# Will this change to a Trainium2 kernel pass its check?

The kernel runs 3 model parts in a row (gptneo, difft, gpt2xl) on the 8 cores of one Trainium2 chip. It is written with Tile and Bass and kept as a source tree under src/, which a build step joins into one file. The check builds it, runs it in the instruction-level simulator with the race detector on, and compares the outputs with a reference. The source before the change passes.

## The change

~~~diff
--- a/src/common/norm.py
+++ b/src/common/norm.py
@@ -17,11 +17,11 @@
     k1 = full + bool(rest) if k1 is None else k1
     return [(128, slice(k0, min(k1, full)))] + ([(rest, slice(full, full + 1))] if rest and k1 > full else [])
 def rsqrt_of(ctx, sums, count, eps, n):
-    v = ctx.small.tile([128, n], F32, name="var", tag="var")
+    v = ctx.small.tile([128, n], F32, name="var", tag="var", bufs=2)
     ctx.nc.vector.tensor_scalar(out=v[:], in0=sums, scalar1=1.0 / count, scalar2=eps, op0=ALU.mult, op1=ALU.add)
     return rsqrt(ctx, v[:])
 def mean_of(ctx, x16, count, n, plus=None):
-    mean = ctx.small.tile([128, n], F32, name="mean", tag="mean")
+    mean = ctx.small.tile([128, n], F32, name="mean", tag="mean", bufs=2)
     sums = column_sums(ctx, x16, count, n)
     if plus is None:
         ctx.nc.vector.tensor_scalar_mul(out=mean[:], in0=sums, scalar1=1.0 / count)
@@ -53,7 +53,7 @@
         out.send(piece)
 def mean_f32(ctx, out, x, count, n):
     nc = ctx.nc
-    total = ctx.small.tile([128, n], F32, name="block_sum", tag="block_sum")
+    total = ctx.small.tile([128, n], F32, name="block_sum", tag="block_sum", bufs=2)
     nc.vector.tensor_reduce(out=total[:], in_=x.rearrange("p k n -> p n k"), axis=AXIS.X, op=ALU.add)
     bank = ctx.mm("st")[:, 0:n]
     nc.tensor.matmul(bank, lhsT=ctx.arena["c.ones"][:], rhs=total[:], start=True, stop=True)
--- a/src/common/rsqrt.py
+++ b/src/common/rsqrt.py
@@ -4,8 +4,8 @@
 STEPS = ((0.703952253, 0.703952253 * 2.38924456), (0.5, 1.5))
 def rsqrt(ctx, v, name="rsqrt"):
     nc, (p, n) = ctx.nc, v.shape
-    y = ctx.small.tile([128, n], F32, name=name, tag=name)[0:p, :]
-    t = ctx.small.tile([128, n], F32, name=name + "_t", tag=name + "_t")[0:p, :]
+    y = ctx.small.tile([128, n], F32, name=name, tag=name, bufs=2)[0:p, :]
+    t = ctx.small.tile([128, n], F32, name=name + "_t", tag=name + "_t", bufs=2)[0:p, :]
     bits = t.bitcast(mybir.dt.int32)
     nc.vector.tensor_scalar(out=bits, in0=v.bitcast(mybir.dt.int32), scalar1=1, scalar2=None, op0=ALU.logical_shift_right)
     nc.vector.tensor_scalar(out=y.bitcast(mybir.dt.int32), in0=bits, scalar1=-1, scalar2=MAGIC, op0=ALU.mult, op1=ALU.add)
--- a/src/difft/attn.py
+++ b/src/difft/attn.py
@@ -2,7 +2,7 @@
 from src.common.norm import rsqrt_of
 from src.common.softmax import add_mask, exp_rows, pipeline
 from src.common.transpose import turn
-from src.common.types import ACTF, ALU, BF16, F32
+from src.common.types import ACTF, ALU, BF16
 from src.difft.config import CHUNKS, E, EPS, OUT_SCALE, VE, tokens
 def attention(ctx, c):
     nc, a = ctx.nc, ctx.arena
@@ -29,7 +29,7 @@
         keys, m = u[1] + 1, ctx.mm()[:, 0:VE]
         for j in range(keys):
             nc.tensor.matmul(m, lhsT=turned[u][:, j, :], rhs=v[:, j, :], start=j == 0, stop=j == keys - 1)
-        sq, total = ctx.work.tile([128, VE], F32, name="mix_sq", tag="mix_sq"), ctx.tiny("mix_ss")
+        sq, total = ctx.work.tile([128, VE], BF16, name="mix_sq", tag="mix_sq", bufs=1), ctx.tiny("mix_ss")
         nc.scalar.activation(out=sq[:], in_=m, func=ACTF.Square, accum_out=total[:])
         r = rsqrt_of(ctx, total[:], VE, EPS, 1)
         nc.vector.tensor_scalar_mul(out=r, in0=r, scalar1=OUT_SCALE)
--- a/src/difft/config.py
+++ b/src/difft/config.py
@@ -9,8 +9,8 @@
     return OWN * len(CHUNKS[c])
 def first_slot(c):
     return OWN if c == "a" else 0
-_AT = {"a": dict(rd0="d.fa", h01="g.db", o1="d.fa", dn1="d.qb", mid1="d.fa", h0="g.ub", qkv="g.ub", att="g.db", o="g.db", mid="g.db", up="d.fa", dn="d.fa", fin="d.qb", out="d.ab"),
-       "b": dict(rd0="d.ub", h01="d.qb", o1="x.a", dn1="x.f", mid1="d.ub", h0="d.fa", qkv="d.qb", att="d.ab", o="d.ab", mid="x.a", up="d.ub", dn="d.db", fin="x.f", out="end")}
+_AT = {"a": dict(rd0="d.fa", h01="g.db", o1="d.fa", dn1="d.qb", mid1="d.fa", h0="g.ub", qkv="g.ub", att="g.db", o="g.db", mid="g.db", up="d.fa", dn="d.fa", fin="d.qb", out="d.ub", out1="d.db"),
+       "b": dict(rd0="d.ub", h01="d.qb", o1="x.a", dn1="x.f", mid1="d.ub", h0="d.fa", qkv="d.qb", att="d.ab", o="d.ab", mid="x.a", up="d.ub", dn="d.db", fin="x.f", out="end", out1="end")}
 def _per_chunk(name, size, first, last):
     return {f"d.{name}.{c}": (size(c), _AT[c].get(first, first), _AT[c].get(last, last)) for c in CHUNKS}
 BUFFERS = {
@@ -41,7 +41,7 @@
     **_per_chunk("sd", lambda c: KD * tokens(c) * 2, "rd0", "dn1"),
     **_per_chunk("rd", lambda c: KD * tokens(c) * 2, "rd0", "fin"),
     **_per_chunk("y", lambda c: KD * slots(c) * 2, "fin", "end"),
-    **_per_chunk("nat", lambda c: D * 2, "fin", "out"),
+    **_per_chunk("nat", lambda c: D * 2, "out", "out1"),
 }
 EXCHANGES = {}
 for _c in CHUNKS:
--- a/src/difft/ffn.py
+++ b/src/difft/ffn.py
@@ -9,7 +9,7 @@
     def done(m, bank):
         f, is_up = m
         if not is_up:
-            gates[f] = ctx.work.tile([128, 512], F32, name="silu", tag="silu")
+            gates[f] = ctx.work.tile([128, 384], F32, name="silu", tag="silu")
             ctx.nc.scalar.activation(out=gates[f][:, 0:n], in_=bank, func=ACTF.Silu)
         else:
             ctx.nc.vector.tensor_tensor(out=hid[:, f, :], in0=bank, in1=gates[f][:, 0:n], op=ALU.mult)
--- a/src/difft/qkv.py
+++ b/src/difft/qkv.py
@@ -8,8 +8,8 @@
     view = bank.rearrange("p (h two a) -> p h two a", h=4, two=2)
     cos = trig[:, 0, g, :].unsqueeze(1).unsqueeze(1).broadcast_to([128, 4, 2, 48])
     sin = trig[:, 1, g, :].unsqueeze(1).broadcast_to([128, 4, 48])
-    by_cos = ctx.work.tile([128, 4, 2, 48], F32, name="by_cos", tag="by_cos")
-    by_sin = ctx.work.tile([128, 4, 2, 48], F32, name="by_sin", tag="by_sin")
+    by_cos = ctx.work.tile([128, 4, 2, 48], F32, name="by_cos", tag="by_cos", bufs=1)
+    by_sin = ctx.work.tile([128, 4, 2, 48], F32, name="by_sin", tag="by_sin", bufs=1)
     out = ctx.work.tile([128, 4, 2, 48], BF16, name="turned", tag="turned")
     nc.vector.tensor_tensor(out=by_cos[:], in0=view, in1=cos, op=ALU.mult)
     nc.vector.tensor_tensor(out=by_sin[:, :, 0, :], in0=view[:, :, 1, :], in1=sin, op=ALU.mult)
--- a/src/gpt2xl/config.py
+++ b/src/gpt2xl/config.py
@@ -14,10 +14,10 @@
     "x.cols": (91 * 4, "g.qa", "end"),
     "x.cols.rows": (256, "load", "g.qa"),
     "x.mask": (4, "load", "x.a"),
-    "x.raw": (RAW * STAGE * 512, "g.db", "d.ab"),
-    "x.kT": (2 * B * PITCH * 2, "d.fa", "x.a"),
+    "x.raw": (RAW * STAGE * 512, "g.ob", "g.ob"),
+    "x.kT": (2 * B * PITCH * 2, "g.ob", "x.a"),
     "x.v": (B * 256 * 2, "d.ab", "x.a"),
-    "x.qz": (6 * ZPITCH * 2, "d.fa", "x.a"),
+    "x.qz": (6 * ZPITCH * 2, "d.ab", "x.a"),
     "x.x3": (SLOTS * 2, "d.qb", "x.a"),
     "x.hs": (SLOTS * 2, "d.qb", "x.a"),
     "x.h": (8 * SLOTS * 2, "d.qb", "x.a"),
--- a/src/gpt2xl/load.py
+++ b/src/gpt2xl/load.py
@@ -37,18 +37,17 @@
     for n, raw in enumerate(ctx.x_raw):
         _past(ctx, raw, "gpt2xl_k_past", n * STAGE)
 def keys(ctx):
-    nc, arena = ctx.nc, ctx.arena
-    kT = arena.new("x.kT", [128, 2, B, PITCH], BF16)
-    nc.gpsimd.memset(arena.new("x.qz", [128, 2, 3, ZPITCH], BF16)[:], 0.0)
+    kT = ctx.arena.new("x.kT", [128, 2, B, PITCH], BF16)
     for n, b in enumerate(range(0, B, STAGE)):
         raw = ctx.x_raw[n % RAW]
         for pair in range(2):
             bank = turn(ctx, [raw[:, j, 2 * pair : 2 * pair + 2, :].rearrange("p h e -> p (h e)") for j in range(STAGE)], 128, 128)
-            evac(ctx, kT[:, pair, b : b + STAGE, 0:PAST], bank)
+            evac(ctx, kT[:, pair, b : b + STAGE, 0:PAST], bank, on="act")
             if pair and b + RAW * STAGE < B:
                 _past(ctx, raw, "gpt2xl_k_past", b + RAW * STAGE)
             yield True
 def values(ctx):
+    ctx.nc.gpsimd.memset(ctx.arena.new("x.qz", [128, 2, 3, ZPITCH], BF16)[:], 0.0)
     ctx.xv = []
     for b in range(0, B, STAGE):
         ctx.xv.append(ctx.arena.piece("x.v", b * 512, [128, STAGE, 4, 64], BF16))
--- a/src/gptneo/config.py
+++ b/src/gptneo/config.py
@@ -7,8 +7,8 @@
     return 128 * len(CHUNKS[c])
 def slots(c):
     return OWN * len(CHUNKS[c])
-_AT = {"a": dict(o1="g.ob", dn1="g.ub", qkv="g.qa", att="g.qb", o="g.qb", mid="g.ob", up="g.fa", dn="g.fa", fin="g.ub", next="g.db", d_mid="g.db"),
-       "b": dict(o1="g.fa", dn1="d.fa", qkv="g.qb", att="g.ob", o="g.ob", mid="g.fa", up="g.ub", dn="g.db", fin="d.fa", next="d.qb", d_mid="x.a")}
+_AT = {"a": dict(sum="g.fa", o1="g.ob", dn1="g.ub", qkv="g.qa", att="g.qb", o="g.qb", mid="g.ob", up="g.fa", dn="g.fa", fin="g.ub", out="d.ub", out1="d.db"),
+       "b": dict(sum="g.db", o1="g.fa", dn1="d.fa", qkv="g.qb", att="g.ob", o="g.ob", mid="g.fa", up="g.ub", dn="g.db", fin="d.fa", out="d.ub", out1="d.db")}
 def _per_chunk(name, size, first, last):
     return {f"g.{name}.{c}": (size(c), _AT[c].get(first, first), _AT[c].get(last, last)) for c in CHUNKS}
 BUFFERS = {
@@ -41,8 +41,8 @@
     **_per_chunk("hid", lambda c: KF * tokens(c) * 2, "up", "dn"),
     **_per_chunk("sd", lambda c: KD * tokens(c) * 2, "dn", "dn1"),
     **_per_chunk("rd", lambda c: KD * tokens(c) * 2, "dn", "fin"),
-    **_per_chunk("y", lambda c: KD * slots(c) * 2, "fin", "d_mid"),
-    **_per_chunk("nat", lambda c: D * 2, "fin", "next"),
+    **_per_chunk("y", lambda c: KD * slots(c) * 2, "sum", "out"),
+    **_per_chunk("nat", lambda c: D * 2, "out", "out1"),
 }
 EXCHANGES = {}
 for _c in CHUNKS:
--- a/src/gptneo/finish.py
+++ b/src/gptneo/finish.py
@@ -3,13 +3,14 @@
 from src.common.types import BF16
 from src.difft import config as difft
 from src.gptneo.config import CHUNKS, D, KD, OWN, slots
+def sums(ctx, c):
+    yield from ctx.ex[f"g.d.{c}"].sums(ctx.arena.new(f"g.y.{c}", [128, KD, slots(c)], BF16))
 def finish(ctx, c):
-    a, nc, n = ctx.arena, ctx.nc, slots(c)
-    y = a.new(f"g.y.{c}", [128, KD, n], BF16)
+    a, nc, y = ctx.arena, ctx.nc, ctx.arena[f"g.y.{c}"]
     first, m = difft.first_slot(c), difft.slots(c)
-    yield from ctx.ex[f"g.d.{c}"].sums(y)
     nc.vector.tensor_add(out=y[:], in0=y[:], in1=a[f"g.x1.{c}"][:])
     yield from norm(ctx, ctx.ex[f"d.h0.{c}"], y[:, 0 : difft.KD, first : first + m], difft.D, m, difft.EPS, ctx.d("g_a"))
-    yield True
-    yield from output.own_tokens(ctx, 0, y, D, CHUNKS[c], OWN, a.new(f"g.nat.{c}", [n, D], BF16))
+def out(ctx, c):
+    a = ctx.arena
+    yield from output.own_tokens(ctx, 0, a[f"g.y.{c}"], D, CHUNKS[c], OWN, a.new(f"g.nat.{c}", [slots(c), D], BF16))
 
--- a/src/schedule.py
+++ b/src/schedule.py
@@ -28,33 +28,32 @@
 def g_qb(c):
     weave(g_qkv.qkv(c, "b"), (chain(g_attn.attention(c, "a"), g_oproj.project(c, "a")), 1, 1))
 def g_ob(c):
-    weave(g_attn.attention(c, "b"), (g_oproj.middle(c, "a"), 3, 1.5))
+    x_load.first_keys(c)
+    weave(g_attn.attention(c, "b"), (x_load.keys(c), 2, 0.7), (g_oproj.middle(c, "a"), 3, 1.5))
     run(g_oproj.project(c, "b"))
 def g_fa(c):
-    weave(chain(g_ffn.up(c, "a"), g_ffn.down(c, "a")), (g_oproj.middle(c, "b"), 6, 2.5))
+    weave(chain(g_ffn.up(c, "a"), g_ffn.down(c, "a")), (g_oproj.middle(c, "b"), 6, 2.5), (g_finish.sums(c, "a"), 23, 4))
 def g_ub(c):
     d_load.weights1(c)
-    weave(g_ffn.up(c, "b"), (g_finish.finish(c, "a"), 2, 1), (d_qkv.qkv(c, "a"), 11, 1.5))
+    weave(g_ffn.up(c, "b"), (g_finish.finish(c, "a"), 4, 1), (d_qkv.qkv(c, "a"), 11, 1.5))
 def g_db(c):
     d_load.weights2(c)
-    x_load.first_keys(c)
-    weave(g_ffn.down(c, "b"), (chain(d_attn.attention(c, "a"), d_oproj.project(c, "a")), 1, 1.2), (d_oproj.middle(c, "a"), 13, 1))
+    weave(g_ffn.down(c, "b"), (chain(d_attn.attention(c, "a"), d_oproj.project(c, "a")), 1, 1.2), (g_finish.sums(c, "b"), 7, 4), (d_oproj.middle(c, "a"), 14, 1))
 def d_fa(c):
-    keys = c.keys = x_load.keys(c)
-    weave(chain(part(keys, 6), d_ffn.up(c, "a"), d_ffn.down(c, "a")), (g_finish.finish(c, "b"), 1, 1.5))
+    weave(chain(d_ffn.up(c, "a"), d_ffn.down(c, "a")), (g_finish.finish(c, "b"), 1, 3))
 def d_qb(c):
-    weave(d_qkv.qkv(c, "b"), (chain(d_finish.finish(c, "a"), x_qkv.first_norm(c), d_finish.out(c, "a")), 3, 1.5))
+    weave(d_qkv.qkv(c, "b"), (chain(d_finish.finish(c, "a"), x_qkv.first_norm(c)), 5, 1.5))
 def d_ab(c):
     x_load.weights1(c)
     x_load.values(c)
-    weave(d_attn.attention(c, "b"), (c.keys, 1, 1))
+    weave(d_attn.attention(c, "b"), (x_qkv.qkv(c), 1, 0.6))
     run(d_oproj.project(c, "b"))
 def x_a(c):
-    weave(chain(x_qkv.qkv(c), x_attn.attention(c), x_oproj.project(c)), (d_oproj.middle(c, "b"), 9, 3))
+    weave(chain(x_attn.attention(c), x_oproj.project(c)), (d_oproj.middle(c, "b"), 4, 3))
 def d_ub(c):
     x_load.weights2(c)
     x_load.weights3(c)
-    weave(d_ffn.up(c, "b"), (x_oproj.middle(c), 3, 2))
+    weave(d_ffn.up(c, "b"), (x_oproj.middle(c), 3, 2), (chain(g_finish.out(c, "a"), g_finish.out(c, "b"), d_finish.out(c, "a")), 2, 0.7))
 def d_db(c):
     run(d_ffn.down(c, "b"))
 def x_f(c):
~~~

## Review

The diff moves the lifetimes of x.raw, x.kT and x.qz in src/gpt2xl/config.py and moves x_qkv.qkv into phase d.ab in src/schedule.py. Starting from that hunk: which buffers of this file does x_qkv.qkv likely fill, and from which phase to which do their entries live?

~~~text
$ cat -n src/gpt2xl/config.py | sed -n '1,60p'
1	B, D, E, PAST, HID, QKV = 48, 1600, 64, 128, 800, 256
2	KD, KF = -(-D // 128), -(-HID // 128)
3	EPS, SCALE = 1e-5, 0.125
4	KEYS, PITCH = PAST + 1, PAST + 2
5	GROUP, ZPITCH = 16, 16 * 34
6	STAGE, RAW = 8, 2
7	OWN, OWNERS = 8, 6
8	SLOTS = KD * OWN
9	BUFFERS = {
10	    "x.wqkv": (KD * 3 * QKV * 2, "d.ab", "x.a"),
11	    "x.wo": (2 * D * 2, "d.ab", "x.a"),
12	    "x.wup": (KD * HID * 2, "d.ub", "x.f"),
13	    "x.wdn": (KF * D * 2, "d.ub", "x.f"),
14	    "x.cols": (91 * 4, "g.qa", "end"),
15	    "x.cols.rows": (256, "load", "g.qa"),
16	    "x.mask": (4, "load", "x.a"),
17	    "x.raw": (RAW * STAGE * 512, "g.db", "d.ab"),
18	    "x.kT": (2 * B * PITCH * 2, "d.fa", "x.a"),
19	    "x.v": (B * 256 * 2, "d.ab", "x.a"),
20	    "x.qz": (6 * ZPITCH * 2, "d.fa", "x.a"),
21	    "x.x3": (SLOTS * 2, "d.qb", "x.a"),
22	    "x.hs": (SLOTS * 2, "d.qb", "x.a"),
23	    "x.h": (8 * SLOTS * 2, "d.qb", "x.a"),
24	    "x.x3b": (SLOTS * 4, "d.qb", "d.ub"),
25	    "x.mean": (OWN * 4, "d.qb", "d.ub"),
26	    "x.qT": (2 * B * 4, "x.a", "x.a"),
27	    "x.vT": (2 * B * 4, "x.a", "x.a"),
28	    "x.mixT": (2 * B * 2, "x.a", "x.a"),
29	    "x.so": (8 * SLOTS * 2, "x.a", "d.ub"),
30	    "x.ro": (8 * SLOTS * 2, "x.a", "d.ub"),
31	    "x.yo": (SLOTS * 2, "d.ub", "d.ub"),
32	    "x.x1": (SLOTS * 4, "d.ub", "end"),
33	    "x.hs2": (SLOTS * 2, "d.ub", "x.f"),
34	    "x.h2": (8 * SLOTS * 2, "d.ub", "x.f"),
35	    "x.hid": (KF * B * 2, "x.f", "x.f"),
36	    "x.sd": (8 * SLOTS * 2, "d.db", "end"),
37	    "x.rd": (8 * SLOTS * 2, "d.db", "end"),
38	    "x.y": (SLOTS * 2, "end", "end"),
39	    "x.rows": (D * 2, "end", "end"),
40	    "x.all": (8 * D * 2, "end", "end"),
41	}
42	EXCHANGES = {
43	    "x.h0": ("tokens", "x.hs", "x.h", KD, OWN, 1),
44	    "x.o": ("sums", "x.so", "x.ro", KD, OWN, 1),
45	    "x.h1": ("tokens", "x.hs2", "x.h2", KD, OWN, 1),
46	    "x.d": ("sums", "x.sd", "x.rd", KD, OWN, 1),
47	}
48	_ALL = ("core_a", "core_b", "hbm")
49	SHARDS = {"gpt2xl_w_up": (None, _ALL), "gpt2xl_b_up": (_ALL,), "gpt2xl_w_down": (_ALL, None)}
~~~

Lines 26 and 27 give x.qT and x.vT the lifetime x.a to x.a, which the diff leaves, while it moves x_qkv.qkv from x_a to d_ab. Candidate hazard one: a tile written in d.ab before its lifetime opens. Does src/gpt2xl/qkv.py create x.qT and x.vT inside qkv, and what does it write first?

~~~text
$ cat -n src/gpt2xl/qkv.py | sed -n '1,60p'
1	from src.common.matmul import weights_still
2	from src.common.norm import blocks, mean_f32, mean_of, norm, spread
3	from src.common.types import ALU, BF16, F32
4	from src.gpt2xl.config import B, D, EPS, GROUP, KD, OWN, OWNERS, PAST, QKV, SCALE
5	def first_norm(ctx):
6	    a, nc, n = ctx.arena, ctx.nc, OWN
7	    x3, h = a.new("x.x3", [128, KD, n], BF16), ctx.ex["x.h0"]
8	    nc.gpsimd.memset(x3[:, KD - 1, :], 0.0)
9	    nc.gpsimd.memset(h.own(0)[:, KD - 1, :], 0.0)
10	    odd = a["d.y.a"][:].rearrange("p k (j two) -> p k j two", two=2)[:, :, :, 1]
11	    nc.vector.tensor_copy(out=x3[:, 0:12, :], in_=odd)
12	    nc.vector.tensor_copy(out=x3[0:64, 12, :], in_=odd[0:64, 0, :])
13	    yield from norm(ctx, h, x3, D, n, EPS, ctx.x("g_a"), ctx.x("b_a"), mean_of(ctx, x3, D, n))
14	    yield True
15	    x3b = a.new("x.x3b", [128, KD, n], F32)
16	    nc.vector.tensor_tensor(out=x3b[:], in0=x3[:], in1=spread(ctx.x("b_o"), n), op=ALU.add)
17	    mean_f32(ctx, a.new("x.mean", [128, n], F32)[:], x3b[:], D, n)
18	def sequences(gathered):
19	    rows = dict(blocks(D))
20	    return lambda k: gathered(k)[0 : rows[k], 0:OWNERS, :]
21	def qkv(ctx):
22	    a, nc = ctx.arena, ctx.nc
23	    qT, vT = a.new("x.qT", [128, 2, B], F32), a.new("x.vT", [128, 2, B], F32)
24	    kT, qz = a["x.kT"], a["x.qz"]
25	    def done(m, bank):
26	        what, pair = m
27	        bias = ctx.x(f"b_{what}", pair)
28	        if what == "q":
29	            nc.vector.tensor_scalar(out=qT[:, pair, :], in0=bank, scalar1=bias, scalar2=SCALE, op0=ALU.add, op1=ALU.mult)
30	            for half in range(2):
31	                spots = qz[64 * half : 64 * half + 64, pair, :, :].rearrange("p g (i w) -> p g i w", w=34)[:, :, :, half]
32	                nc.vector.tensor_copy(out=spots, in_=qT[64 * half : 64 * half + 64, pair, :].rearrange("p (g i) -> p g i", i=GROUP))
33	        elif what == "k":
34	            nc.vector.tensor_scalar(out=kT[:, pair, :, PAST], in0=bank, scalar1=bias, scalar2=None, op0=ALU.add)
35	        else:
36	            nc.vector.tensor_scalar(out=vT[:, pair, :], in0=bank, scalar1=bias, scalar2=None, op0=ALU.add)
37	    def weight(k, m):
38	        col = "qkv".index(m[0]) * QKV + m[1] * 128
39	        return ctx.xw["qkv"](k)[:, col : col + 128]
40	    yield from weights_still(ctx, [((what, pair), 128) for what in "qkv" for pair in range(2)], range(KD), weight, sequences(ctx.ex["x.h0"]), B, done)
~~~

Which places in the whole of src/ define how a lifetime is turned into addresses, namely where BUFFERS, the arena class and the order of phases appear?

~~~text
$ grep -rnE 'BUFFERS|class Arena|PHASES|def (new|piece|place|enter|phase)' src
src/main.py:13:    buffers = {**gptneo.BUFFERS, **difft.BUFFERS, **gpt2xl.BUFFERS, **{n: (size, "load", last) for n, size in consts.BUFFERS.items()}}
src/gptneo/config.py:14:BUFFERS = {
src/schedule.py:64:PHASES = [
src/schedule.py:81:ORDER = [name for name, _, _ in PHASES]
src/schedule.py:84:        for _, exchanges, phase in PHASES:
src/common/arena.py:29:class Arena:
src/common/arena.py:33:    def new(self, name, shape, dtype):
src/common/arena.py:41:    def piece(self, name, at, shape, dtype):
src/common/consts.py:17:BUFFERS = {"c.ident": 256, "c.causal": 256, "c.far": 256, "c.ones": 512, "c.ones16": 256}
src/difft/config.py:16:BUFFERS = {
src/build.py:181:    def place(name):
src/gpt2xl/config.py:9:BUFFERS = {
~~~

Yes: qkv creates x.qT and x.vT on line 23 and writes them on lines 29 and 36, now in d.ab, while lines 26-27 of the config open them at x.a. The grep showed Arena at src/common/arena.py:29 and new at 33. How does new turn lifetimes into addresses?

~~~text
$ cat -n src/common/arena.py | sed -n '1,60p'
1	import random
2	from src.common.types import size_of
3	LINE = 64
4	def _place(names, spans):
5	    placed, offsets = [], {}
6	    for name in names:
7	        size, lo, hi = spans[name]
8	        spot = 0
9	        for start, end in sorted((o, o + n) for o, n, a, b in placed if a <= hi and lo <= b):
10	            if spot + size <= start:
11	                break
12	            spot = max(spot, end)
13	        placed.append((spot, size, lo, hi))
14	        offsets[name] = spot
15	    return offsets, max(o + n for o, n, _, _ in placed)
16	def pack(buffers, order, tries=60):
17	    at, spans = {s: n for n, s in enumerate(order)}, {}
18	    for name, (size, first, last) in buffers.items():
19	        spans[name] = (-(-size // LINE) * LINE, at[first], at[last])
20	        assert at[first] <= at[last], name
21	    need = max(sum(n for n, lo, hi in spans.values() if lo <= s <= hi) for s in range(len(order)))
22	    draw, names = random.Random(1), sorted(spans, key=lambda b: (-spans[b][0], b))
23	    best = _place(names, spans)
24	    for _ in range(tries):
25	        if best[1] > need:
26	            noise = {b: spans[b][0] * (spans[b][2] - spans[b][1] + 1) ** draw.uniform(0, 1) * draw.uniform(0.5, 1.5) for b in names}
27	            best = min(best, _place(sorted(names, key=lambda b: -noise[b]), spans), key=lambda r: r[1])
28	    return best
29	class Arena:
30	    def __init__(self, pool, buffers, order):
31	        self.pool, self.buffers, self.tiles = pool, buffers, {}
32	        self.offsets, self.used = pack(buffers, order)
33	    def new(self, name, shape, dtype):
34	        free = size_of(dtype)
35	        for n in shape[1:]:
36	            free *= n
37	        assert free <= self.buffers[name][0], (name, free, self.buffers[name])
38	        assert name not in self.tiles, name
39	        self.tiles[name] = self.pool.tile(list(shape), dtype, name=name.replace(".", "_"), offset=self.offsets[name])
40	        return self.tiles[name]
41	    def piece(self, name, at, shape, dtype):
42	        free = size_of(dtype)
43	        for n in shape[1:]:
44	            free *= n
45	        assert at + free <= self.buffers[name][0], (name, at, free)
46	        key = f"{name}.{at}"
47	        self.tiles[key] = self.pool.tile(list(shape), dtype, name=key.replace(".", "_"), offset=self.offsets[name] + at)
48	        return self.tiles[key]
49	    def __getitem__(self, name):
50	        return self.tiles[name]
~~~

Lines 9 and 39 show that only entries with overlapping phase spans are kept apart, and new passes a fixed offset to pool.tile. Hazard one now: x.qT and x.vT may be placed over entries that end at d.ab. From the diff's hunk in src/difft/config.py: which entries are live in d.ab but end before x.a?

~~~text
$ cat -n src/difft/config.py | sed -n '1,60p'
1	T, D, HID, E, VE = 512, 1536, 512, 96, 192
2	KD, KF = D // 128, HID // 128
3	EPS, SCALE, OUT_SCALE, LAM0 = 1e-5, 0.102062073, 0.4, 0.6
4	CHUNKS = {"a": (0,), "b": (1, 2, 3)}
5	OWN = 16
6	def tokens(c):
7	    return 128 * len(CHUNKS[c])
8	def slots(c):
9	    return OWN * len(CHUNKS[c])
10	def first_slot(c):
11	    return OWN if c == "a" else 0
12	_AT = {"a": dict(rd0="d.fa", h01="g.db", o1="d.fa", dn1="d.qb", mid1="d.fa", h0="g.ub", qkv="g.ub", att="g.db", o="g.db", mid="g.db", up="d.fa", dn="d.fa", fin="d.qb", out="d.ab"),
13	       "b": dict(rd0="d.ub", h01="d.qb", o1="x.a", dn1="x.f", mid1="d.ub", h0="d.fa", qkv="d.qb", att="d.ab", o="d.ab", mid="x.a", up="d.ub", dn="d.db", fin="x.f", out="end")}
14	def _per_chunk(name, size, first, last):
15	    return {f"d.{name}.{c}": (size(c), _AT[c].get(first, first), _AT[c].get(last, last)) for c in CHUNKS}
16	BUFFERS = {
17	    "d.wqkv": (KD * 576 * 2, "g.ub", "d.qb"),
18	    "d.wo": (2 * D * 2, "g.ub", "d.ab"),
19	    "d.wgu": (KD * 2 * HID * 2, "g.db", "d.ub"),
20	    "d.wdn": (KF * D * 2, "g.db", "d.db"),
21	    "d.cols": (24 * 4, "g.qa", "x.a"),
22	    "d.cols.rows": (256, "load", "g.qa"),
23	    "d.raw": (768 + 384, "load", "g.qa"),
24	    "d.trig": (4 * 2 * 48 * 2, "load", "d.qb"),
25	    "d.gh": (VE * 4, "g.qa", "d.ab"),
26	    "d.cut": (4, "g.qa", "d.ab"),
27	    "d.kT": (2 * T * 2, "g.ub", "d.ab"),
28	    "d.v": (4 * VE * 2, "g.ub", "d.ab"),
29	    **_per_chunk("h0s", lambda c: KD * slots(c) * 2, "h0", "h01"),
30	    **_per_chunk("h0", lambda c: KD * tokens(c) * 2, "h0", "qkv"),
31	    **_per_chunk("h0n", lambda c: KD * tokens(c) * 2, "qkv", "qkv"),
32	    **_per_chunk("qT", lambda c: 2 * tokens(c) * 2, "qkv", "att"),
33	    **_per_chunk("mixT", lambda c: 2 * tokens(c) * 2, "att", "o"),
34	    **_per_chunk("so", lambda c: KD * tokens(c) * 2, "o", "o1"),
35	    **_per_chunk("ro", lambda c: KD * tokens(c) * 2, "o", "mid"),
36	    **_per_chunk("yo", lambda c: KD * slots(c) * 2, "mid", "mid"),
37	    **_per_chunk("x1", lambda c: KD * slots(c) * 4, "mid", "fin"),
38	    **_per_chunk("hs", lambda c: KD * slots(c) * 2, "mid", "mid1"),
39	    **_per_chunk("hag", lambda c: KD * tokens(c) * 2, "mid", "up"),
40	    **_per_chunk("hid", lambda c: KF * tokens(c) * 2, "up", "dn"),
41	    **_per_chunk("sd", lambda c: KD * tokens(c) * 2, "rd0", "dn1"),
42	    **_per_chunk("rd", lambda c: KD * tokens(c) * 2, "rd0", "fin"),
43	    **_per_chunk("y", lambda c: KD * slots(c) * 2, "fin", "end"),
44	    **_per_chunk("nat", lambda c: D * 2, "fin", "out"),
45	}
46	EXCHANGES = {}
47	for _c in CHUNKS:
48	    EXCHANGES[f"d.h0.{_c}"] = ("tokens", f"d.h0s.{_c}", f"d.h0.{_c}", KD, slots(_c), 2)
49	    EXCHANGES[f"d.o.{_c}"] = ("sums", f"d.so.{_c}", f"d.ro.{_c}", KD, slots(_c), 2)
50	    EXCHANGES[f"d.h1.{_c}"] = ("tokens", f"d.hs.{_c}", f"d.hag.{_c}", KD, slots(_c), 2)
51	    EXCHANGES[f"d.d.{_c}"] = ("sums", f"d.sd.{_c}", f"d.rd.{_c}", KD, slots(_c), 2)
52	_ALL = ("core_a", "core_b", "hbm")
53	SHARDS = {
54	    **{f"difft_w_{n}": (None, _ALL) for n in ("q", "k", "v", "mgate", "mup")},
55	    "difft_w_o": (_ALL, None),
56	    "difft_w_mdown": (_ALL, None),
57	}
~~~

Entries ending at d.ab include d.wo, d.gh, d.cut, d.kT and d.v on lines 18 and 25-28, plus d.qT.b and d.mixT.b; arena lines 9-15 may share any with x.qT and x.vT. How does pool.tile in the library treat a fixed offset that overlaps a tile still in use?

~~~text
$ grep -rnE 'offset.*(overlap|tile|alloc)|overlap|release.*(tile|slot|overlap)|deadlock' lib/concourse
(library or docs, not printed)
~~~

The library matches left open how a fixed offset is treated. From the offset argument on src/common/arena.py:39: do the docs state whether such a tile waits for earlier holders, and what a later access to an earlier holder then meets?

~~~text
$ grep -rnE 'offset=|fixed offset|released|slot.*(wait|free)|stale|older tile|earlier tile' docs
(library or docs, not printed)
~~~

The grep pointed to 02-tile.md lines 48-66 and 206 in the docs: line 48 covers tiles placed by offset and their waits for earlier holders, and line 206, on manual_schedule, says that the compile stops where one instruction requires a slot that nothing but a later one on its own engine gives back. What do lines 46-66 say of late users of a holder?

~~~text
$ cat -n docs/trainium-docs/programming-models/02-tile.md | sed -n '44,68p'
(library or docs, not printed)
~~~

Line 48 has the first write to a tile placed by offset wait for the last use of tiles written before it on the same bytes, so d.wo, if it lies under x.qT and is used later, would block x.qT. The grep put PHASES at src/schedule.py:64. What is the order of phases, and does d_ab run the project of chunk b after the weave?

~~~text
$ cat -n src/schedule.py | sed -n '40,100p'
40	    x_load.first_keys(c)
41	    weave(g_ffn.down(c, "b"), (chain(d_attn.attention(c, "a"), d_oproj.project(c, "a")), 1, 1.2), (d_oproj.middle(c, "a"), 13, 1))
42	def d_fa(c):
43	    keys = c.keys = x_load.keys(c)
44	    weave(chain(part(keys, 6), d_ffn.up(c, "a"), d_ffn.down(c, "a")), (g_finish.finish(c, "b"), 1, 1.5))
45	def d_qb(c):
46	    weave(d_qkv.qkv(c, "b"), (chain(d_finish.finish(c, "a"), x_qkv.first_norm(c), d_finish.out(c, "a")), 3, 1.5))
47	def d_ab(c):
48	    x_load.weights1(c)
49	    x_load.values(c)
50	    weave(d_attn.attention(c, "b"), (c.keys, 1, 1))
51	    run(d_oproj.project(c, "b"))
52	def x_a(c):
53	    weave(chain(x_qkv.qkv(c), x_attn.attention(c), x_oproj.project(c)), (d_oproj.middle(c, "b"), 9, 3))
54	def d_ub(c):
55	    x_load.weights2(c)
56	    x_load.weights3(c)
57	    weave(d_ffn.up(c, "b"), (x_oproj.middle(c), 3, 2))
58	def d_db(c):
59	    run(d_ffn.down(c, "b"))
60	def x_f(c):
61	    weave(chain(x_ffn.up(c), x_ffn.down(c)), (d_finish.finish(c, "b"), 8, 4))
62	def end(c):
63	    run(d_finish.out(c, "b"), x_ffn.finish(c))
64	PHASES = [
65	    ("load", ("g.h0.a", "g.h0.b"), lambda c: start(c)),
66	    ("g.qa", (), lambda c: g_qa(c)),
67	    ("g.qb", ("g.o.a",), lambda c: g_qb(c)),
68	    ("g.ob", ("g.h1.a", "g.o.b"), lambda c: g_ob(c)),
69	    ("g.fa", ("g.h1.b", "g.d.a"), lambda c: g_fa(c)),
70	    ("g.ub", ("d.h0.a",), lambda c: g_ub(c)),
71	    ("g.db", ("g.d.b", "d.o.a", "d.h1.a"), lambda c: g_db(c)),
72	    ("d.fa", ("d.h0.b", "d.d.a"), lambda c: d_fa(c)),
73	    ("d.qb", ("x.h0",), lambda c: d_qb(c)),
74	    ("d.ab", ("d.o.b",), lambda c: d_ab(c)),
75	    ("x.a", ("d.h1.b", "x.o"), lambda c: x_a(c)),
76	    ("d.ub", ("x.h1", "d.d.b"), lambda c: d_ub(c)),
77	    ("d.db", ("x.d",), lambda c: d_db(c)),
78	    ("x.f", (), lambda c: x_f(c)),
79	    ("end", (), lambda c: end(c)),
80	]
81	ORDER = [name for name, _, _ in PHASES]
82	def trace(ctx):
83	    with ctx.tc.manual_schedule():
84	        for _, exchanges, phase in PHASES:
85	            for name in exchanges:
86	                open_exchange(ctx, name)
87	            phase(ctx)
88	            ctx.mesh.next_phase()
89	        ctx.mesh.close()
~~~

Yes: line 51 runs d_oproj.project for chunk b after the weave of d_ab that will hold x_qkv.qkv, and line 83 sets manual_schedule. The diff's hunk in src/gptneo/config.py changes further entries. Do any g entries end at d.ab?

~~~text
$ cat -n src/gptneo/config.py | sed -n '1,60p'
1	T, D, HEADS, E, HID = 640, 2048, 2, 128, 1024
2	KD, KF = D // 128, HID // 128
3	EPS, SCALE = 1e-5, 0.0884
4	CHUNKS = {"a": (0, 1), "b": (2, 3, 4)}
5	OWN = 16
6	def tokens(c):
7	    return 128 * len(CHUNKS[c])
8	def slots(c):
9	    return OWN * len(CHUNKS[c])
10	_AT = {"a": dict(o1="g.ob", dn1="g.ub", qkv="g.qa", att="g.qb", o="g.qb", mid="g.ob", up="g.fa", dn="g.fa", fin="g.ub", next="g.db", d_mid="g.db"),
11	       "b": dict(o1="g.fa", dn1="d.fa", qkv="g.qb", att="g.ob", o="g.ob", mid="g.fa", up="g.ub", dn="g.db", fin="d.fa", next="d.qb", d_mid="x.a")}
12	def _per_chunk(name, size, first, last):
13	    return {f"g.{name}.{c}": (size(c), _AT[c].get(first, first), _AT[c].get(last, last)) for c in CHUNKS}
14	BUFFERS = {
15	    "g.wq": (KD * HEADS * E * 2, "load", "g.qb"),
16	    "g.wk": (KD * HEADS * E * 2, "load", "g.qb"),
17	    "g.wv": (KD * HEADS * E * 2, "load", "g.qb"),
18	    "g.wo": (HEADS * D * 2, "load", "g.ob"),
19	    "g.wup": (KD * HID * 2, "load", "g.ub"),
20	    "g.wdn": (KF * D * 2, "load", "g.db"),
21	    "g.cols1": (32 * 4, "load", "load"),
22	    "g.cols1.rows": (256, "load", "load"),
23	    "g.cols.rows": (256, "load", "g.qa"),
24	    "g.cols": (72 * 4, "g.qa", "d.fa"),
25	    "g.kT": (HEADS * T * 2, "g.qa", "g.ob"),
26	    "g.v": (5 * HEADS * E * 2, "g.qa", "g.ob"),
27	    "g.xT": (KD * 80 * 4, "g.qa", "g.fa"),
28	    "g.xmean": (80 * 4, "g.qa", "g.fa"),
29	    "g.own": (D * 2, "load", "g.qa"),
30	    "g.xn": (D * 2, "load", "g.qa"),
31	    **_per_chunk("h0s", lambda c: KD * slots(c) * 2, "load", "g.qb"),
32	    **_per_chunk("h0", lambda c: KD * tokens(c) * 2, "load", "qkv"),
33	    **_per_chunk("qT", lambda c: HEADS * tokens(c) * 2, "qkv", "att"),
34	    **_per_chunk("mixT", lambda c: HEADS * tokens(c) * 2, "att", "o"),
35	    **_per_chunk("so", lambda c: KD * tokens(c) * 2, "o", "o1"),
36	    **_per_chunk("ro", lambda c: KD * tokens(c) * 2, "o", "mid"),
37	    **_per_chunk("yo", lambda c: KD * slots(c) * 2, "mid", "mid"),
38	    **_per_chunk("x1", lambda c: KD * slots(c) * 4, "mid", "fin"),
39	    **_per_chunk("hs", lambda c: KD * slots(c) * 2, "mid", "up"),
40	    **_per_chunk("hag", lambda c: KD * tokens(c) * 2, "mid", "up"),
41	    **_per_chunk("hid", lambda c: KF * tokens(c) * 2, "up", "dn"),
42	    **_per_chunk("sd", lambda c: KD * tokens(c) * 2, "dn", "dn1"),
43	    **_per_chunk("rd", lambda c: KD * tokens(c) * 2, "dn", "fin"),
44	    **_per_chunk("y", lambda c: KD * slots(c) * 2, "fin", "d_mid"),
45	    **_per_chunk("nat", lambda c: D * 2, "fin", "next"),
46	}
47	EXCHANGES = {}
48	for _c in CHUNKS:
49	    EXCHANGES[f"g.h0.{_c}"] = ("tokens", f"g.h0s.{_c}", f"g.h0.{_c}", KD, slots(_c), 2)
50	    EXCHANGES[f"g.o.{_c}"] = ("sums", f"g.so.{_c}", f"g.ro.{_c}", KD, slots(_c), 2)
51	    EXCHANGES[f"g.h1.{_c}"] = ("tokens", f"g.hs.{_c}", f"g.hag.{_c}", KD, slots(_c), 2)
52	    EXCHANGES[f"g.d.{_c}"] = ("sums", f"g.sd.{_c}", f"g.rd.{_c}", KD, slots(_c), 4)
53	_ALL = ("core_a", "core_b", "hbm")
54	SHARDS = {
55	    **{f"gptneo_w_{n}": (None, _ALL) for n in ("q", "k", "v", "up")},
56	    "gptneo_w_o": (_ALL, None),
57	    "gptneo_w_down": (_ALL, None),
58	    "gptneo_b_up": (_ALL,),
59	}
~~~

No g entry on lines 10-45 or in the diff ends at d.ab, so the candidates stay d.wo, d.gh, d.cut, d.kT, d.v, d.qT.b and d.mixT.b. Each has to be used after x.qT is first written to close a cycle. Which lines of src/difft create and use these names?

~~~text
$ grep -rnE '"d\.(wo|kT|v|gh|cut)"|d\.(qT|mixT)\.|dw\[|piece\(' src/difft
src/difft/config.py:18:    "d.wo": (2 * D * 2, "g.ub", "d.ab"),
src/difft/config.py:25:    "d.gh": (VE * 4, "g.qa", "d.ab"),
src/difft/config.py:26:    "d.cut": (4, "g.qa", "d.ab"),
src/difft/config.py:27:    "d.kT": (2 * T * 2, "g.ub", "d.ab"),
src/difft/config.py:28:    "d.v": (4 * VE * 2, "g.ub", "d.ab"),
src/difft/attn.py:9:    kT, v, qT = a["d.kT"], a["d.v"], a[f"d.qT.{c}"]
src/difft/attn.py:10:    mixT = a.new(f"d.mixT.{c}", [E, 2, tokens(c)], BF16)
src/difft/attn.py:21:        nc.vector.tensor_scalar(out=e1, in0=e1, scalar1=inv1, scalar2=a["d.cut"][:], op0=ALU.mult, op1=ALU.mult)
src/difft/attn.py:37:        nc.vector.scalar_tensor_tensor(out=mixed[u][:].rearrange("p h e -> p (h e)"), in0=m, scalar=r, in1=a["d.gh"][:], op0=ALU.mult, op1=ALU.mult)
src/difft/ffn.py:17:    yield from weights_still(ctx, order, range(KD), lambda k, m: ctx.dw["gu"](k)[:, m[1] * HID + m[0] * 128 : m[1] * HID + (m[0] + 1) * 128], ctx.ex[f"d.h1.{c}"], n, done, lead=3, pieces=2)
src/difft/ffn.py:24:    yield from weights_still(ctx, [(d, 128) for d in range(KD)], range(KF), lambda k, d: ctx.dw["dn"](k)[:, d * 128 : (d + 1) * 128], lambda k: hid[:, k, :], n, done)
src/difft/load.py:10:    w["o"] = Panels(ctx, "d.wo", VE, D, 2, BF16, part=E)
src/difft/load.py:24:    lam, raw = arena.piece("d.raw", 0, [128, 4, 96], BF16), arena.piece("d.raw", 768, [128, VE], BF16)
src/difft/load.py:36:    cut = arena.new("d.cut", [128, 1], F32)
src/difft/load.py:39:    nc.vector.tensor_copy(out=arena.new("d.gh", [128, VE], F32)[:], in_=raw[:])
src/difft/qkv.py:23:        a.new("d.kT", [E, 2, T], BF16)
src/difft/qkv.py:24:        a.new("d.v", [128, 4, VE], BF16)
src/difft/qkv.py:25:    qT = a.new(f"d.qT.{c}", [E, 2, tokens(c)], BF16)
src/difft/qkv.py:36:                evac(ctx, a["d.v"][:, g, :], bank)
src/difft/qkv.py:41:            evac(ctx, a["d.kT"][:, :, g * 128 : (g + 1) * 128], view[:, 2:4, :])
src/difft/qkv.py:43:                     lambda k, col: ctx.dw["qkv"](k)[:, col : col + (VE if col else 2 * VE)], done)
src/difft/oproj.py:8:    sums, mixT = ctx.ex[f"d.o.{c}"], a[f"d.mixT.{c}"]
src/difft/oproj.py:12:    yield from weights_still(ctx, [(d, 128) for d in range(KD)], range(2), lambda h, d: ctx.dw["o"](h)[:, d * 128 : (d + 1) * 128], lambda h: mixT[:, h, :], n, done)
~~~

Attention uses d.kT, d.v, d.qT.b, d.mixT.b, d.cut and d.gh on lines 9, 10, 21 and 37 of attn.py, and project reads d.wo through dw["o"] and d.mixT on lines 8-12 of oproj.py. Following x.qT and the weave of d_ab: who else names x.qT or x.vT in src/, and is any placement override present?

~~~text
$ grep -rnE 'x\.(qT|vT)|def (weave|run|part|chain)|\.offsets|next\(|yield from weights_still|Arena\(|arena\.used' src
src/gptneo/ffn.py:10:    yield from weights_still(ctx, [(f, 128) for f in range(KF)], range(KD), lambda k, f: ctx.gw["up"](k)[:, f * 128 : (f + 1) * 128], ctx.ex[f"g.h1.{c}"], n, done, lead=3, pieces=2)
src/gptneo/ffn.py:17:    yield from weights_still(ctx, [(d, 128) for d in range(KD)], range(KF), lambda k, d: ctx.gw["dn"](k)[:, d * 128 : (d + 1) * 128], lambda k: hid[:, k, :], n, done)
src/gptneo/qkv.py:45:    yield from weights_still(ctx, outs, range(KD), lambda k, m: ctx.gw[m[0]](k)[:, m[1] * E : (m[1] + 1) * E], ctx.ex[f"g.h0.{c}"], n, done, lead=2, pieces=2)
src/gptneo/oproj.py:12:    yield from weights_still(ctx, [(d, 128) for d in range(KD)], range(HEADS), lambda h, d: ctx.gw["o"](h)[:, d * 128 : (d + 1) * 128], lambda h: mixT[:, h, :], n, done)
src/common/norm.py:15:def parts(count, k0=0, k1=None):
src/common/ctx.py:17:        self.arena = Arena(stack.enter_context(tc.sbuf_pool(name="arena", bufs=1)), buffers, order)
src/common/arena.py:32:        self.offsets, self.used = pack(buffers, order)
src/common/arena.py:39:        self.tiles[name] = self.pool.tile(list(shape), dtype, name=name.replace(".", "_"), offset=self.offsets[name])
src/common/arena.py:47:        self.tiles[key] = self.pool.tile(list(shape), dtype, name=key.replace(".", "_"), offset=self.offsets[name] + at)
src/common/order.py:1:def run(*stages):
src/common/order.py:5:def weave(main, *sides):
src/common/order.py:11:                open_[n] = next(stage, None) is not None
src/common/order.py:16:def chain(*stages):
src/common/order.py:19:def part(stage, units):
src/common/order.py:21:        if next(stage, None) is None:
src/difft/ffn.py:17:    yield from weights_still(ctx, order, range(KD), lambda k, m: ctx.dw["gu"](k)[:, m[1] * HID + m[0] * 128 : m[1] * HID + (m[0] + 1) * 128], ctx.ex[f"d.h1.{c}"], n, done, lead=3, pieces=2)
src/difft/ffn.py:24:    yield from weights_still(ctx, [(d, 128) for d in range(KD)], range(KF), lambda k, d: ctx.dw["dn"](k)[:, d * 128 : (d + 1) * 128], lambda k: hid[:, k, :], n, done)
src/difft/oproj.py:12:    yield from weights_still(ctx, [(d, 128) for d in range(KD)], range(2), lambda h, d: ctx.dw["o"](h)[:, d * 128 : (d + 1) * 128], lambda h: mixT[:, h, :], n, done)
src/gpt2xl/config.py:26:    "x.qT": (2 * B * 4, "x.a", "x.a"),
src/gpt2xl/config.py:27:    "x.vT": (2 * B * 4, "x.a", "x.a"),
src/gpt2xl/attn.py:8:    kT, qz, vT = a["x.kT"], a["x.qz"], a["x.vT"]
src/gpt2xl/ffn.py:16:    yield from weights_still(ctx, outs, range(KD), lambda k, f: w(k)[:, f * 128 : f * 128 + width[f]], sequences(ctx.ex["x.h1"]), B, done)
src/gpt2xl/qkv.py:23:    qT, vT = a.new("x.qT", [128, 2, B], F32), a.new("x.vT", [128, 2, B], F32)
src/gpt2xl/qkv.py:40:    yield from weights_still(ctx, [((what, pair), 128) for what in "qkv" for pair in range(2)], range(KD), weight, sequences(ctx.ex["x.h0"]), B, done)
src/gpt2xl/oproj.py:6:def partial(ctx, name, ks, weight, moving):
~~~

The grep showed vT is fetched again at src/gpt2xl/attn.py:8, in x_a, and Arena is built once at src/common/ctx.py:17 with pack offsets. It did not show the body of weave or its draining. Left unread: the computed offsets, so the overlap stays likely. Does the check stop on a wait cycle for x.qT or x.vT?

## Verdict

1. The change moves x_qkv.qkv from x_a to a side of the weave in d_ab. qkv.py:23 creates x.qT and x.vT, and lines 29 and 36 write them on nc.vector. config.py:26-27 of gpt2xl still opens both at x.a.
2. Before, arena.py:9 made that safe: entries ending at d.ab may share bytes with them, and their users in d_ab preceded the writes.
3. Now d.wo, d.kT, d.v, d.gh, d.cut, d.qT.b and d.mixT.b (difft/config.py:18, 25-28, 32-33) are live and may lie under them. arena.py:39 passes the offset without a phase check. The Tile page makes a first write wait for the last use of earlier tiles on those bytes.
4. Heaviest risk: d.wo. oproj.py:12 reads it in project(c, "b"), which schedule.py:51 runs after the weave, and it takes mixT.b from attention. Under manual_schedule (line 83) the vector write of x.qT waits for that read, while attention's vector work at attn.py:21 and 37 likely stands behind it. That closes a cycle. If d.mixT.b were written after x.vT instead, it would wait for the use of x.vT in x_a, where gpt2xl/attn.py:8 looks the tile up.
5. Open: the offsets were not computed, so the overlap is likely, not proved. x.kT, x.v and x.qz have entries covering d.ab. The smaller bufs, the BF16 mix_sq, total SBUF size and the moved sums and out stages were not followed and stay open; they weigh less. Outcome: likely deadlock.

Forecast: deadlock.

## The check

~~~text
tile_stack_gptneo_difft_gpt2xl.py: 38 modules, 1347 lines
E   concourse.bass_interp.DeadlockException: Deadlock detected!
E   Tile x_wup_0_3978 (needed by I-5657, InstRemoteWaitInc from src/common/stream.py:12) is waiting for a slot of tag 'offset=49536 bytes=11200 bufs=1 align_bytes=32' of pool 'arena' (bufs=1); live tiles on the bytes of that tag's free slots: x_v_0_3218, x_v_4096_3226, x_v_8192_3234.
E   Tile x_qT_3289 (needed by I-3332, InstTensorScalarPtr from src/gpt2xl/qkv.py:29) is waiting for a slot of tag 'offset=134656 bytes=384 bufs=1 align_bytes=32' of pool 'arena' (bufs=1); live tiles on the bytes of that tag's free slots: d_wo_0_1883.
E   If tiles on the same bytes must be live at the same time, give one of them other bytes, for example with offset= or a larger ring window.
Core 0 deadlocked waiting for tile slot x_wup_0_3978 (space=SB, bytes=1433600, tag=Some("offset=49536 bytes=11200 bufs=1 align_bytes=32_arena_111")) in I-5657
Core 0 deadlocked waiting for tile slot x_qT_3289 (space=SB, bytes=49152, tag=Some("offset=134656 bytes=384 bufs=1 align_bytes=32_arena_111")) in I-3332
(cores stuck: [0]; every core's waits and its program are in check.log)
1 failed
~~~

## Finding the cause

The output answers the question: x_qT, needed by I-3332 from src/gpt2xl/qkv.py:29, waits for bytes held by d_wo_0_1883, and x_wup for bytes held by x_v tiles. The message does not show who still uses d_wo. Which lines of check.log tie d_wo_0_1883, I-3332 or their engines to waiting instructions?

~~~text
$ grep -rnE 'd_wo_0_1883|I-3332|x_vT_|oproj.py' check.log
2:Core 0, ins I-3333, InstTensorCopy from src/gpt2xl/qkv.py:32 deadlocked waiting for instruction I-3332, InstTensorScalarPtr from src/gpt2xl/qkv.py:29 to complete in instruction I-3333
3:Core 0, ins I-3334, InstTensorCopy from src/gpt2xl/qkv.py:32 deadlocked waiting for instruction I-3332, InstTensorScalarPtr from src/gpt2xl/qkv.py:29 to complete in instruction I-3334
1309:Core 0, ins I-3771, InstTensorTensor from src/difft/oproj.py:17 deadlocked waiting for instruction I-3770, InstTensorTensor from src/common/shared.py:44 to complete in instruction I-3771
1310:Core 0, ins I-3771, InstTensorTensor from src/difft/oproj.py:17 deadlocked waiting for instruction I-3693, InstTensorTensor from src/common/shared.py:44 to complete in instruction I-3771
1311:Core 0, ins I-3773, InstActivation from src/common/norm.py:40 deadlocked waiting for instruction I-3771, InstTensorTensor from src/difft/oproj.py:17 to complete in instruction I-3773
2435:Core 0, ins I-3806, InstTensorTensor from src/gpt2xl/attn.py:42 deadlocked waiting for instruction I-3771, InstTensorTensor from src/difft/oproj.py:17 to start in instruction I-3806
2736:Core 0, ins I-3864, InstTensorTensor from src/common/norm.py:49 deadlocked waiting for instruction I-3771, InstTensorTensor from src/difft/oproj.py:17 to complete in instruction I-3864
2810:Core 0, ins I-3882, InstTensorTensor from src/common/norm.py:49 deadlocked waiting for instruction I-3771, InstTensorTensor from src/difft/oproj.py:17 to complete in instruction I-3882
4011:Core 0, ins I-3924, InstMemset from src/gpt2xl/oproj.py:10 deadlocked waiting for instruction I-5638, InstRemoteWaitInc from src/common/exchange.py:55 to start in instruction I-3924
4012:Core 0, ins I-3926, InstMatmult from src/gpt2xl/oproj.py:16 deadlocked waiting for instruction I-3807, InstTensorTensor from src/gpt2xl/attn.py:42 to complete in instruction I-3926
4013:Core 0, ins I-3926, InstMatmult from src/gpt2xl/oproj.py:16 deadlocked waiting for instruction I-3806, InstTensorTensor from src/gpt2xl/attn.py:42 to complete in instruction I-3926
4014:Core 0, ins I-3926, InstMatmult from src/gpt2xl/oproj.py:16 deadlocked waiting for instruction I-3822, InstMatmult from src/gpt2xl/attn.py:35 to start in instruction I-3926
4015:Core 0, ins I-3926, InstMatmult from src/gpt2xl/oproj.py:16 deadlocked waiting for instruction I-3920, InstMatmult from src/gpt2xl/attn.py:35 to start in instruction I-3926
4016:Core 0, ins I-3927, InstMatmult from src/gpt2xl/oproj.py:16 deadlocked waiting for instruction I-3921, InstTensorTensor from src/gpt2xl/attn.py:42 to complete in instruction I-3927
4017:Core 0, ins I-3927, InstMatmult from src/gpt2xl/oproj.py:16 deadlocked waiting for instruction I-3923, InstTensorScalarPtr from src/gpt2xl/attn.py:43 to complete in instruction I-3927
4018:Core 0, ins I-3927, InstMatmult from src/gpt2xl/oproj.py:16 deadlocked waiting for instruction I-3922, InstTensorTensor from src/gpt2xl/attn.py:42 to complete in instruction I-3927
[cut]
~~~

The earlier grep put weave at src/common/order.py:5 and its body was left unread; the deadlock message names a write from qkv.py:29 that precedes the use of d_wo. Does weave drain every side before it returns, so that project of chunk b comes after all writes of x.qT in the written order?

~~~text
$ cat -n src/common/order.py | sed -n '1,25p'
1	def run(*stages):
2	    for stage in stages:
3	        for _ in stage:
4	            pass
5	def weave(main, *sides):
6	    due = [float(start) for _, start, _ in sides]
7	    open_ = [True] * len(sides)
8	    for unit, _ in enumerate(main, 1):
9	        for n, (stage, _, every) in enumerate(sides):
10	            while open_[n] and unit >= due[n]:
11	                open_[n] = next(stage, None) is not None
12	                due[n] += every
13	    for n, (stage, _, _) in enumerate(sides):
14	        if open_[n]:
15	            run(stage)
16	def chain(*stages):
17	    for stage in stages:
18	        yield from stage
19	def part(stage, units):
20	    for _ in range(units):
21	        if next(stage, None) is None:
22	            return
23	        yield True
~~~

Yes: lines 13-15 of src/common/order.py run each open side to its end, so every write of x.qT precedes project(c, "b"). check.log lines 2-3 show I-3333 and I-3334 stuck behind I-3332, the write held by d_wo. With x.qT and x.vT opened at d.ab, does the build find an order and fit memory?

The message names x_qT, 384 bytes at offset 134656, first written by I-3332 (src/gpt2xl/qkv.py:29), waiting while d_wo_0_1883 holds those bytes. src/gpt2xl/config.py:26 opens x.qT at x.a, and d.wo ends at d.ab (src/difft/config.py:18), so arena.py:9 let them share. The change put x_qkv.qkv into the weave of d_ab, which drains it before run(d_oproj.project(c, "b")) reads d.wo (oproj.py:12). The write thus waits for a read written after it. That read likely waits in turn for instructions held behind the write on its engine. x.vT on line 27 has the same stale span. The x_wup wait on x_v tiles is likely a later consequence, since x.v ends in x.a and attention of x.a never ran.

~~~diff
--- a/src/gpt2xl/config.py
+++ b/src/gpt2xl/config.py
@@ -23,8 +23,8 @@
     "x.h": (8 * SLOTS * 2, "d.qb", "x.a"),
     "x.x3b": (SLOTS * 4, "d.qb", "d.ub"),
     "x.mean": (OWN * 4, "d.qb", "d.ub"),
-    "x.qT": (2 * B * 4, "x.a", "x.a"),
-    "x.vT": (2 * B * 4, "x.a", "x.a"),
+    "x.qT": (2 * B * 4, "d.ab", "x.a"),
+    "x.vT": (2 * B * 4, "d.ab", "x.a"),
     "x.mixT": (2 * B * 2, "x.a", "x.a"),
     "x.so": (8 * SLOTS * 2, "x.a", "d.ub"),
     "x.ro": (8 * SLOTS * 2, "x.a", "d.ub"),
~~~

The packing keeps x.qT and x.vT apart from d.wo and the other entries that end at d.ab, so the build likely finds an order and the check should pass. A remaining risk is that the new packing needs more SBUF than the pools leave, which was not computed.

~~~text
tile_stack_gptneo_difft_gpt2xl.py: 38 modules, 1347 lines
Relative error of output 0 in the simulator: 4.760e-03
Relative error of output 1 in the simulator: 6.751e-03
Relative error of output 2 in the simulator: 8.003e-03
1 passed
~~~

## Why

The change moved x_qkv.qkv from x_a into the weave of d_ab in src/schedule.py, but src/gpt2xl/config.py still opened x.qT and x.vT at x.a. Because d.wo ends at d.ab, the packing in src/common/arena.py was free to put x.qT on its bytes. The failed build shows x_qT, written at src/gpt2xl/qkv.py:29, waiting for bytes held by d_wo, which project of chunk b reads after that weave. Opening both tiles at d.ab made the check pass. The printed lines do not show the rest of the wait cycle, and the patch altered both spans together, so the runs do not isolate x.vT or the x_wup wait on x_v tiles. Here the order held where x.qT's listed span opened in the phase that creates it, and failed where it opened one phase later.

Read before the verdict: src/gpt2xl/config.py:1-60, src/gpt2xl/qkv.py:1-60, src/common/arena.py:1-60, src/difft/config.py:1-60, docs/trainium-docs/programming-models/02-tile.md:44-68, src/schedule.py:40-100, src/gptneo/config.py:1-60.
